# Will this change to a Trainium2 kernel pass its check?

The kernel runs 3 model parts in a row (bertb, ebf, cerebras) on the 8 cores of one Trainium2 chip. It is written with Tile and Bass and kept as a source tree under src/, which a build step joins into one file. The check builds it, runs it in the instruction-level simulator with the race detector on, and compares the outputs with a reference. The source before the change passes.

## The change

~~~diff
--- a/src/common/exchange.py
+++ b/src/common/exchange.py
@@ -41,4 +41,18 @@
     k.nc.gpsimd.wait_ge(k.s.granted, ARRIVED * 3)
 def engines(rank):
     return 16 if rank < 4 else 8
+def probe(k, i):
+    for arm in k.nc.gpsimd.switch_core_id(n=128):
+        rank = arm.logical % N_CORE
+        phys = groups.logical_to_physical_core_id(arm.logical - rank)
+        to = type(arm.pa).from_phys(phys)
+        mask = groups.get_dma_mask_from_physical(arm.pa.phys, phys)
+        k.nc.gpsimd.remote_dma(
+            out_ap=k.t["par"][rank : rank + 1, 5 + i : 6 + i], in_ap=k.t["par"][0:1, 4:5], remote_sem=k.s.rx[f"probe{i}{rank}"], local_sem=k.s.first["probe_sent"], pid=to.pnc, routing_id=to.rid, dma_engine_mask=mask
+        )
+    for arm in k.nc.gpsimd.switch_core_id(n=128):
+        if arm.logical % N_CORE == 0:
+            for r in range(N_CORE):
+                k.nc.gpsimd.wait_ge(k.s.rx[f"probe{i}{r}"], engines(r))
+                k.nc.gpsimd.nop()
 
--- a/src/common/sems.py
+++ b/src/common/sems.py
@@ -14,8 +14,8 @@
     granted: object
     done: tuple
 ATT = ("sc", "mx", "nm", "rw", "rc", "st", "ex", "av", "mv")
-RX = ("mix0a", "mix0b", "mix0c", "key0", "key1", "val0", "val1", "hand", "seg2", "mix2a", "mix2b", "row2a", "row2b", "sum2a", "sum2b", "out0", "out1", "out2a", "out2b", "kv_free", "hand_free", "cer_free")
-FIRST = ("pid", "wk", "wq", "wv", "x0", "x1", "x2", "x3", "x4", "vec", "row", "rows0", "xpad", "own", "bcast", "bcast0", "pbpad", "row1", "row2", "vec2", "xs2", "ebf_bias0", "ebf_bias1")
+RX = ("mix0a", "mix0b", "mix0c", "key0", "key1", "val0", "val1", "hand", "seg2", "mix2a", "mix2b", "row2a", "row2b", "sum2a", "sum2b", "out0", "out1", "out2a", "out2b", "kv_free", "hand_free", "cer_free") + tuple(f"probe{i}{r}" for i in range(3) for r in range(8))
+FIRST = ("pid", "wk", "wq", "wv", "x0", "x1", "x2", "x3", "x4", "vec", "row", "rows0", "xpad", "own", "bcast", "bcast0", "pbpad", "row1", "row2", "vec2", "xs2", "ebf_bias0", "ebf_bias1", "probe_sent")
 def alloc(tc):
     new = tc.alloc_semaphore
     return Sems(
--- a/src/schedule.py
+++ b/src/schedule.py
@@ -68,6 +68,7 @@
     n = mix.send_segs(k, n)
     n = mix.send_rest(k, n)
     padded = n.pool
+    exchange.probe(k, 0)
     n = ffn.zero_rows(k, n)
     load.late_sync(k)
     ebf_load.rows(k, n.pool)
@@ -128,6 +129,7 @@
     exchange.close(k, n, k.s.done[0])
     return n
 def cerebras(k, n, pid):
+    exchange.probe(k, 1)
     n = cer_load.masks(k, n)
     cer_load.residual(k, pid)
     n = cer_project.emit(k, n)
@@ -135,6 +137,7 @@
     n = cer_out.emit(k, n)
     n = cer_mlp.emit(k, n)
     exchange.collect(k, "out1", ebf_output.SENDS, k.s.done[1], k.dram["y1"])
+    exchange.probe(k, 2)
     for i in range(2):
         n = cer_mlp.total(k, n, i)
         cer_output.send(k, n, i)
~~~

## Review

The diff adds probe to src/common/exchange.py and calls it three times in src/schedule.py. This look reads the exchange file: what do the neighbouring functions do with ARRIVED and the granted semaphore, and which engine counts do they use?

~~~text
$ cat -n src/common/exchange.py | sed -n '1,60p'
1	from concourse import replica_groups as groups
2	N_CORE = 8
3	ARRIVED = 16
4	def scatter(k, out, in_, sem, pattern):
5	    k.nc.gpsimd.remote_dma_broadcast_einops(out, in_, remote_sem=k.s.rx[sem], local_sem=k.s.tx, rearrange=pattern)
6	def gather(k, out, in_, sem, pattern, **sizes):
7	    k.nc.gpsimd.remote_dma_broadcast_einops(out, in_, remote_sem=k.s.rx[sem], local_sem=k.s.tx, repeat=pattern, sizes=sizes or None)
8	def grant(k, sem, pe=0, dve=0):
9	    if pe:
10	        k.nc.gpsimd.wait_ge(k.s.pe, pe)
11	    if dve:
12	        k.nc.gpsimd.wait_ge(k.s.dve, dve)
13	    k.nc.gpsimd.remote_sem_update_broadcast(remote_sem=k.s.rx[sem], local_sem=k.s.granted)
14	def granted(k, sem):
15	    k.nc.gpsimd.wait_ge(k.s.rx[sem], ARRIVED)
16	def arms(k):
17	    for arm in k.nc.gpsimd.switch_core_id(n=128):
18	        rank = arm.logical % N_CORE
19	        phys = groups.logical_to_physical_core_id(arm.logical - rank)
20	        to = type(arm.pa).from_phys(phys)
21	        mask = groups.get_dma_mask_from_physical(arm.pa.phys, phys)
22	        def send(out, in_, sem):
23	            k.nc.gpsimd.remote_dma(
24	                out_ap=out, in_ap=in_, remote_sem=k.s.rx[sem], local_sem=k.s.sent, pid=to.pnc, routing_id=to.rid, dma_engine_mask=mask
25	            )
26	        yield rank, send
27	def collect(k, sem, count, done, buffer):
28	    k.nc.gpsimd.clobber_nop([k.nc.gpsimd.lower_ap(buffer[:])])
29	    for arm in k.nc.gpsimd.switch_core_id(n=128):
30	        if arm.logical % N_CORE == 0:
31	            k.nc.gpsimd.wait_ge(k.s.rx[sem], count * sum(engines(r) for r in range(N_CORE)))
32	    k.nc.gpsimd.nop().then_inc(done, 1)
33	def close(k, n, done):
34	    for sem, count in ((k.s.pe, n.pe), (k.s.act, n.act), (k.s.dve, n.dve)):
35	        k.nc.gpsimd.wait_ge(sem, count)
36	    k.nc.gpsimd.nop().then_inc(done, 1)
37	def leave(k, broadcasts, sends):
38	    for arm in k.nc.gpsimd.switch_core_id(n=128):
39	        k.nc.gpsimd.wait_ge(k.s.sent, engines(arm.logical % N_CORE) * sends)
40	    k.nc.gpsimd.wait_ge(k.s.tx, ARRIVED * broadcasts)
41	    k.nc.gpsimd.wait_ge(k.s.granted, ARRIVED * 3)
42	def engines(rank):
43	    return 16 if rank < 4 else 8
~~~

The diff's hunks in src/schedule.py place the three probes after mix.send_rest, at the head of cerebras and after exchange.collect. This look asks what stands before and after each of those places in the order of the schedule.

~~~text
$ cat -n src/schedule.py | sed -n '1,80p'
1	from contextlib import ExitStack
2	from src.bertb import attend_order, ffn, load, mix, norms, output, project
3	from src.bertb import plan as bertb_plan
4	from src.cerebras import attend as cer_attend
5	from src.cerebras import fold
6	from src.cerebras import load as cer_load
7	from src.cerebras import mlp as cer_mlp
8	from src.cerebras import out as cer_out
9	from src.cerebras import output as cer_output
10	from src.cerebras import plan as cer_plan
11	from src.cerebras import project as cer_project
12	from src.common import arena as A
13	from src.common import consts, exchange, sems, stream, vec
14	from src.common.kernel import Kernel
15	from src.common.types import BF16, Counts
16	from src.ebf import attend as ebf_attend
17	from src.ebf import gate, hand, merge, mlp, norm_in, taps
18	from src.ebf import load as ebf_load
19	from src.ebf import output as ebf_output
20	from src.ebf import plan as ebf_plan
21	from src.ebf import project as ebf_project
22	def run(tc, ins, outs):
23	    nc = tc.nc
24	    with ExitStack() as stack:
25	        arena = A.Arena(nc, stack)
26	        t = consts.tensors(arena) | bertb_plan.tensors(arena) | ebf_plan.tensors(arena)
27	        early, late = t | cer_plan.early(arena), cer_plan.tensors(arena)
28	        t = early | late
29	        shapes = {"y0": [1280, 768], "y1": [768, 768], "y1_all": [256, 768], "xpad": [264, 768], "pbpad": [12, ebf_plan.PB]}
30	        dram = {name: nc.dram_tensor(f"{name}_rows", shape, BF16) for name, shape in shapes.items()}
31	        k = Kernel(nc, sems.alloc(tc), t, {}, arena, ins, dram)
32	        d0, d1 = k.s.done
33	        first = [x[:] for x in early.values()] + [arena.psum[:]] + [dram[x][:] for x in ("y1", "y1_all", "xpad", "pbpad")]
34	        with tc.tile_critical(name="bertb_ebf", done={(d0, 1): [dram["y0"][:]], (d0, 2): first}):
35	            first_loads(k)
36	            pid = nc.sync.partition_id()
37	            k.u.update(stream.place(arena, bertb_plan.units(ins) + ebf_plan.units(ins, dram["pbpad"], pid) + cer_plan.units(ins, pid)))
38	            first += [u.tensor[:] for u in k.u.values()]
39	            n = bertb(k, pid)
40	            n = ebf(k, n, pid)
41	        store(nc, tc, pid, [(outs[0][:, :], dram["y0"][:, :])])
42	        last = [x[:] for name, x in late.items() if name != "y2_all0"] + [t[name][:] for name in cer_plan.FROM_BEFORE]
43	        last += [u.tensor[:] for u in k.u.values() if u.name.startswith("cerebras")] + [arena.psum[:], dram["y1_all"][:]]
44	        with tc.tile_critical(name="cerebras", done={(d1, 1): [dram["y1"][:]], (d1, 2): [t["y2_all0"][:]], (d1, 3): last}):
45	            cerebras(k, n, pid)
46	        pairs = [(outs[2][128 * i : 128 * i + 128, :], t[f"y2_all{i}"][:]) for i in range(2)]
47	        store(nc, tc, pid, [(outs[1][:, :], dram["y1"][:, :])] + pairs)
48	def first_loads(k):
49	    consts.load_id(k.nc, k.s, k.t)
50	    load.first(k)
51	def bertb(k, pid):
52	    nc, s, t = k.nc, k.s, k.t
53	    n = consts.emit(nc, s, Counts(), k.arena, t)
54	    early = [u for u in k.u.values() if not u.after]
55	    stream.load(nc, s, early[:6])
56	    load.rows_sync(k)
57	    load.own_sync(k, pid)
58	    vec.load(nc, s, k.ins, t["vec_rows"])
59	    cer_load.columns(k, pid)
60	    load.own_last(k, pid)
61	    stream.load(nc, s, early[6:])
62	    ebf_load.position_bias(k)
63	    n = project.frames(k, n)
64	    n = project.emit(k, n)
65	    n = project.half_of_b(k, n)
66	    n = attend_order.emit(k, n)
67	    n = ffn.pads(k, n)
68	    n = mix.send_segs(k, n)
69	    n = mix.send_rest(k, n)
70	    padded = n.pool
71	    n = ffn.zero_rows(k, n)
72	    load.late_sync(k)
73	    ebf_load.rows(k, n.pool)
74	    ffn.residual(k)
75	    n = vec.transpose(nc, s, n, k.arena, t["vec_rows"], t["ident"], t["vec"], 4)
76	    n = ffn.project(k, n, padded)
77	    stream.load(nc, s, [u for u in k.u.values() if 0 < u.after <= ebf_plan.PE_PROJECT])
78	    projected = n.pe
79	    n = norms.norm_a(k, n)
80	    exchange.grant(k, "kv_free", pe=projected)
~~~

The second and third probes of the diff lie in the cerebras function of src/schedule.py. This look asks what the rest of that function does around them and where the kernel ends.

~~~text
$ cat -n src/schedule.py | sed -n '81,160p'
81	    normed = n.dve
82	    n = taps.gate(k, n)
83	    n = taps.merge(k, n)
84	    before_up = n
85	    ffn.up(k, n, normed)
86	    n = ffn.down(k, before_up)
87	    n = norms.norm_m1(k, n, bertb_plan.PE_DOWN + 1)
88	    return taps.select(k, n)
89	def ebf(k, n, pid):
90	    n = norm_in.emit(k, n)
91	    n = ebf_project.keys_values(k, n)
92	    ebf_project.send(k, n)
93	    n = taps.prob_rows(k, n)
94	    n = norms.norm_m0(k, n, bertb_plan.PE_END)
95	    exchange.grant(k, "hand_free", dve=n.dve)
96	    n = gate.up(k, n)
97	    n = ebf_project.queries(k, n)
98	    queries = n
99	    n = gate.scale(k, n)
100	    ebf_attend.begin(k, queries._replace(pe=n.pe))
101	    n = gate.gains(k, n)
102	    n = taps.late_pads(k, n)
103	    n = ebf_attend.emit(k, n)
104	    output.send(k, n)
105	    n = cer_load.zero(k, n)
106	    cer_load.rows(k, n, pid)
107	    stream.load(k.nc, k.s, [u for u in k.u.values() if u.after > ebf_plan.PE_PROJECT])
108	    n = merge.project(k, n)
109	    n = merge.emit(k, n)
110	    n = fold.bias_column(k, n)
111	    column = n.dve
112	    n = mlp.norm_m(k, n)
113	    normed = n.dve
114	    n = fold.keys_queries(k, n, column, 3)
115	    n = mlp.turn(k, n, normed)
116	    before_up = n
117	    mlp.up(k, n, n.dve)
118	    n = fold.weights(k, n, "kq", ebf_plan.PE_NORM_M + 1)
119	    n = mlp.down(k, before_up._replace(dve=n.dve))
120	    n = hand.norm_rows(k, n)
121	    normed = n.dve
122	    n = fold.values(k, n, 1)
123	    n = hand.send(k, n, normed)
124	    n = fold.weights(k, n, "v", ebf_plan.PE_HAND + 1)
125	    exchange.grant(k, "cer_free", dve=n.dve)
126	    ebf_output.send(k, n)
127	    exchange.collect(k, "out0", output.SENDS, k.s.done[0], k.dram["y0"])
128	    exchange.close(k, n, k.s.done[0])
129	    return n
130	def cerebras(k, n, pid):
131	    n = cer_load.masks(k, n)
132	    cer_load.residual(k, pid)
133	    n = cer_project.emit(k, n)
134	    n = cer_attend.emit(k, n)
135	    n = cer_out.emit(k, n)
136	    n = cer_mlp.emit(k, n)
137	    exchange.collect(k, "out1", ebf_output.SENDS, k.s.done[1], k.dram["y1"])
138	    for i in range(2):
139	        n = cer_mlp.total(k, n, i)
140	        cer_output.send(k, n, i)
141	        exchange.collect(k, "out2" + "ab"[i], 1, k.s.done[1], k.t[f"y2_all{i}"])
142	    exchange.leave(k, 15, output.SENDS + ebf_output.SENDS + 2)
143	def store(nc, tc, pid, pairs):
144	    with tc.If(pid == 0):
145	        for out, src in pairs:
146	            nc.sync.dma_start(out=out, in_=src)
~~~

The probe in the diff writes row rank, columns 5 to 7 of k.t["par"] and reads row 0, column 4. This look asks where the tile par is allocated, written and read across src.

~~~text
$ grep -rnE '"par"|\bpar\b' src
src/ebf/norm_in.py:9:    norm.stats(nc, s, n.dve, n.pool, halves(x), t["stat"], LOC, 16, EPS, t["par"], shift=False)
src/ebf/hand.py:13:    norm.stats(nc, s, n.dve, n.pool, halves(x), t["stat"], m, 0, EPS, t["par"], shift=False)
src/ebf/mlp.py:11:    norm.stats(nc, s, n.dve, n.pool, x, t["stat"], OWN, 0, EPS, t["par"], shift=False)
src/ebf/merge.py:41:        nc.vector.tensor_scalar(t["pairT"][:, :, edge], t["pairT"][:, :, edge], t["par"][:, side : side + 1], None, ALU.mult).then_inc(s.dve, 1)
src/ebf/gate.py:52:    nc.gpsimd.tensor_tensor(t["var_g"][:, 1:2], t["var_g"][:, 0:1], t["par"][0:LOC, 4:5], ALU.pow).then_inc(s.pool, 1)
src/ebf/gate.py:75:        nc.vector.tensor_scalar(t["uT"][:, :, edge], t["uT"][:, :, edge], t["par"][:, side : side + 1], None, ALU.mult).then_inc(s.dve, 1)
src/common/norm.py:4:def stats(nc, s, dve, pool, x, stat, m, base, eps, par, shift=True):
src/common/norm.py:10:    rstd(nc, s, dve + 3, pool, stat, m, base, eps, par)
src/common/norm.py:13:def rstd(nc, s, dve, pool, stat, m, base, eps, par):
src/common/norm.py:18:    nc.gpsimd.tensor_tensor(col(RSTD), col(VAR), par[0:m, 4:5], ALU.pow).then_inc(s.pool, 1)
src/common/consts.py:13:            ("par", [128, 8], F32, 3840),
src/common/consts.py:26:    nc.vector.memset(t["par"][:, 4:5], -0.5).then_inc(s.dve, 1)
src/common/consts.py:34:    par, row, bit = t["par"], t["id_row"], t["bit"]
src/common/consts.py:44:    nc.vector.tensor_copy(par[:, 0:1], index[:, 1:2]).then_inc(s.dve, 1)
src/common/consts.py:45:    nc.vector.tensor_scalar(par[:, 1:2], index[:, 1:2], -1.0, 1.0, ALU.mult, ALU.add).then_inc(s.dve, 1)
src/common/consts.py:46:    nc.vector.tensor_scalar(par[:, 2:3], index[:, 0:1], 0.5, None, ALU.is_gt).then_inc(s.dve, 1)
src/common/consts.py:47:    nc.vector.tensor_scalar(par[:, 3:4], index[:, 0:1], 6.5, None, ALU.is_lt).then_inc(s.dve, 1)
src/cerebras/mlp.py:21:    norm.rstd(nc, s, dve + 1, pool, stat, 128, base, EPS, t["par"])
src/cerebras/project.py:32:    nc.vector.tensor_scalar(t["qb2"][:], t["qb_raw"][:, 0:128], t["par"][:, 1:2], None, ALU.mult).then_inc(s.dve, 1)
src/cerebras/project.py:34:    nc.vector.scalar_tensor_tensor(t["qb2"][:], t["qb_raw"][:, 128:256], t["par"][:, 0:1], t["qb2"][:], ALU.mult, ALU.add).then_inc(s.dve, 1)
src/cerebras/plan.py:14:FROM_BEFORE = ("ident", "ones", "vec", "par", "stat", "hand_all", "rows2", "bqk2")
src/cerebras/load.py:24:    nc, s, mask, par = k.nc, k.s, k.t["mask"], k.t["par"]
src/cerebras/load.py:32:    nc.vector.tensor_scalar(mask[:, 2, :], mask[:, 0, :], par[:, 1:2], None, ALU.mult).then_inc(s.dve, 1)
src/cerebras/load.py:34:    nc.vector.scalar_tensor_tensor(mask[:, 2, :], mask[:, 1, :], par[:, 0:1], mask[:, 2, :], ALU.mult, ALU.add).then_inc(s.dve, 1)
src/bertb/project.py:50:    mask = k.t["par"][0:rows, 0:1].bitcast(U32).unsqueeze(1).broadcast_to([rows, i, 64])
src/bertb/project.py:111:    nc, s, par = k.nc, k.s, k.t["par"]
src/bertb/project.py:120:        keep = par[0:64, 1 - half : 2 - half]
src/bertb/attend.py:92:        nc.vector.tensor_scalar(t["kept"][:, half, 0:nq], rinv, t["par"][0:64, 1 - half : 2 - half], None, ALU.mult).then_inc(s.dve, 1)
src/bertb/norms.py:14:    norm.rstd(nc, s, n.dve + 3, n.pool, stat, 64, 0, EPS, k.t["par"])
src/bertb/norms.py:27:    norm.stats(nc, s, n.dve, n.pool, x1, t["stat"], 120, 16, EPS, t["par"], shift=False)
src/bertb/norms.py:59:    norm.stats(nc, s, n.dve, n.pool, ps, t["stat"], 120, 16, EPS, t["par"], shift=False)
~~~

The grep placed par at offset 3840 with shape [128, 8] in src/common/consts.py and its lines showed uses of columns 0 to 4; leave waits on sent, not probe_sent. The open hazards are unwaited sends, semaphore supply, byte sharing and blocking. This look asks who lies near offset 3840 and when column 4 is set.

~~~text
$ cat -n src/common/consts.py | sed -n '1,55p'
1	from concourse import bass
2	from src.common import arena as A
3	from src.common.types import ALU, BF16, F32, U32
4	def tensors(arena):
5	    return A.table(
6	        arena, A.CONST, A.DIAG,
7	        [
8	            ("ident", [128, 128], BF16, 0),
9	            ("flip", [128, 128], BF16, 256),
10	            ("ones", [128, 512], BF16, 512),
11	            ("vec", [128, 384], F32, 1536),
12	            ("vec_rows", [128, 3, 128], BF16, 3072),
13	            ("par", [128, 8], F32, 3840),
14	            ("pid", [128, 1], U32, 3872),
15	            ("id_row", [128, 2], BF16, 3904),
16	            ("bit", [128, 1], U32, 3936),
17	            ("stat", [128, 32], F32, 3968),
18	        ],
19	    )
20	def load_id(nc, s, t):
21	    nc.sync.dma_start(out=t["pid"][0:1], in_=bass.AP(nc.partition_id_tensor, 0, [[1, 1], [1, 1]])).then_inc(s.first["pid"], 16)
22	def emit(nc, s, n, arena, t):
23	    nc.vector.memset(t["rows0"][:], 0.0).then_inc(s.dve, 1)
24	    nc.vector.memset(t["vec_rows"][:], 0.0).then_inc(s.dve, 1)
25	    nc.vector.memset(t["ones"][:], 1.0).then_inc(s.dve, 1)
26	    nc.vector.memset(t["par"][:, 4:5], -0.5).then_inc(s.dve, 1)
27	    nc.gpsimd.memset(t["ident"][:], 0.0).then_inc(s.pool, 1)
28	    nc.gpsimd.memset(t["flip"][:], 0.0).then_inc(s.pool, 1)
29	    nc.gpsimd.wait_ge(s.pool, n.pool + 2)
30	    for name, base, step, width in (("ident", 0, -1, 128), ("flip", -119, 1, 128)):
31	        nc.gpsimd.affine_select(
32	            out=t[name][:], in_=t[name][:], compare_op=ALU.not_equal, fill=1.0, base=base, pattern=[[step, width]], channel_multiplier=1
33	        ).then_inc(s.pool, 1)
34	    par, row, bit = t["par"], t["id_row"], t["bit"]
35	    nc.vector.wait_ge(s.first["pid"], 16)
36	    nc.vector.tensor_copy(row[0:1, 0:1], t["pid"][0:1]).then_inc(s.dve, 1)
37	    nc.vector.tensor_scalar(bit[0:1], t["pid"][0:1], 1, None, ALU.bitwise_and).then_inc(s.dve, 1)
38	    nc.vector.wait_ge(s.dve, n.dve + 6)
39	    nc.vector.tensor_copy(row[0:1, 1:2], bit[0:1]).then_inc(s.dve, 1)
40	    nc.tensor.wait_ge(s.dve, n.dve + 7)
41	    index = arena.bank(7, 128, 2)
42	    nc.tensor.matmul(index, t["ones"][0:1, 0:128], row[0:1, :], start=True, stop=True).then_inc(s.pe, 1)
43	    nc.vector.wait_ge(s.pe, n.pe + 1)
44	    nc.vector.tensor_copy(par[:, 0:1], index[:, 1:2]).then_inc(s.dve, 1)
45	    nc.vector.tensor_scalar(par[:, 1:2], index[:, 1:2], -1.0, 1.0, ALU.mult, ALU.add).then_inc(s.dve, 1)
46	    nc.vector.tensor_scalar(par[:, 2:3], index[:, 0:1], 0.5, None, ALU.is_gt).then_inc(s.dve, 1)
47	    nc.vector.tensor_scalar(par[:, 3:4], index[:, 0:1], 6.5, None, ALU.is_lt).then_inc(s.dve, 1)
48	    return n._replace(pe=n.pe + 1, pool=n.pool + 4, dve=n.dve + 11)
~~~

The diff adds 24 names to RX and one to FIRST in src/common/sems.py, and the earlier results did not show how those are allotted. This look asks how they are allocated and whether any is shared.

~~~text
$ cat -n src/common/sems.py | sed -n '1,50p'
1	from typing import NamedTuple
2	N_LOAD = 8
3	class Sems(NamedTuple):
4	    pe: object
5	    act: object
6	    dve: object
7	    pool: object
8	    load: tuple
9	    first: dict
10	    att: dict
11	    rx: dict
12	    tx: object
13	    sent: object
14	    granted: object
15	    done: tuple
16	ATT = ("sc", "mx", "nm", "rw", "rc", "st", "ex", "av", "mv")
17	RX = ("mix0a", "mix0b", "mix0c", "key0", "key1", "val0", "val1", "hand", "seg2", "mix2a", "mix2b", "row2a", "row2b", "sum2a", "sum2b", "out0", "out1", "out2a", "out2b", "kv_free", "hand_free", "cer_free")
18	FIRST = ("pid", "wk", "wq", "wv", "x0", "x1", "x2", "x3", "x4", "vec", "row", "rows0", "xpad", "own", "bcast", "bcast0", "pbpad", "row1", "row2", "vec2", "xs2", "ebf_bias0", "ebf_bias1")
19	def alloc(tc):
20	    new = tc.alloc_semaphore
21	    return Sems(
22	        pe=new("pe"),
23	        act=new("act"),
24	        dve=new("dve"),
25	        pool=new("pool"),
26	        load=tuple(new(f"load{i}") for i in range(N_LOAD)),
27	        first={k: new(f"first_{k}") for k in FIRST},
28	        att={k: new(f"att_{k}") for k in ATT},
29	        rx={k: new(f"rx_{k}") for k in RX},
30	        tx=new("tx"),
31	        sent=new("sent"),
32	        granted=new("granted"),
33	        done=(new("done0"), new("done1")),
34	    )
~~~

The probe calls remote_dma with a 4-byte element and a mask of 16 or 8 engines, which the lines read so far do not judge. This look asks where the libraries define remote_dma, its limits, and the semaphore supply.

~~~text
$ grep -rnE 'def (remote_dma|alloc_semaphore|switch_core_id|get_dma_mask_from_physical|tile_critical|clobber_nop)|free_semaphores|out of semaphores|[Nn]o (free|more) semaphore|NUM_SEM|remote_dma.*(must|limit|queue)' lib/concourse
(library or docs, not printed)
~~~

Lines 8 to 19 of consts.py put pid at 3872, so par's 32 bytes are bounded by it; sems.py gives each name its own semaphore. The grep pointed to bass_core_rust.pyi lines 242 and 275: what do the stubs demand of element size?

~~~text
$ cat -n lib/concourse/bass_core_rust.pyi | sed -n '236,300p'
(library or docs, not printed)
~~~

The pages on the chip may state the limits of a remote transfer, of the semaphore pool and of completion at kernel end. Which lines in docs state them?

~~~text
$ grep -rnE 'remote_dma|[0-9]+ semaphores|local_sem|semaphore.*(pool|limit|leak|nonzero|non-zero)|outstanding|in flight|Switch|switch_core_id' docs
(library or docs, not printed)
~~~

The earlier grep named the out-of-semaphores text in bacc.py, while the size of the pool and the check of unfinished transfers were not shown. Which library lines state the pool size, descriptor-ring bounds or a check at kernel end?

~~~text
$ grep -rnE 'num_semaphores|N_SEMAPHORES|semaphores? (range|pool|budget|count)|range\([0-9]+, 256\)|ring.{0,30}(full|capacity|overflow|depth)|(outstanding|in-flight|in flight|unfinished|pending).{0,40}(DMA|dma|remote|end)|local_sem.{0,60}(wait|must|never)' lib/concourse
(library or docs, not printed)
~~~

The pool-size lines were not shown; the docs and stubs showed no rule on element size. The grep pointed to open_sends.py lines 2 and 654, a refusal about local_sem counts that GpSimd has not waited for. In what case does that refusal fire?

~~~text
$ cat -n lib/concourse/open_sends.py | sed -n '595,674p'
(library or docs, not printed)
~~~

Whether the refusal read in open_sends.py covers the probes is open; probe sends inside a branch, and the diff has no wait on probe_sent. Does src wait for tx or sent before its existing branches, and where do those and the broadcasts stand?

~~~text
$ grep -rnE '\.tx\b|s\.sent|s\.granted|exchange\.(arms|leave|gather|scatter|grant)|switch_core_id|(gather|scatter)\(k|REBASE|rebase' src
src/ebf/output.py:6:    for rank, to_rank0 in exchange.arms(k):
src/ebf/hand.py:7:    nc.gpsimd.wait_ge(s.tx, 112)
src/ebf/hand.py:10:    exchange.gather(k, k.dram["y1_all"][:, :], x, "seg2", "R p f -> S (R p) f")
src/ebf/hand.py:26:    exchange.granted(k, "hand_free")
src/ebf/hand.py:29:    exchange.gather(k, to, mine, "hand", "R p f -> S p R f")
src/ebf/project.py:58:    nc.gpsimd.wait_ge(s.tx, 48)
src/ebf/project.py:59:    exchange.granted(k, "kv_free")
src/ebf/project.py:65:        exchange.gather(k, to, mine, f"key{i}", "R p f -> S p R f")
src/ebf/project.py:68:        exchange.gather(k, t["value_all"][:, :, part], t["value_own"][:, part], f"val{i}", "R (g i) f -> S (R i) g f", g=6)
src/schedule.py:80:    exchange.grant(k, "kv_free", pe=projected)
src/schedule.py:95:    exchange.grant(k, "hand_free", dve=n.dve)
src/schedule.py:125:    exchange.grant(k, "cer_free", dve=n.dve)
src/schedule.py:142:    exchange.leave(k, 15, output.SENDS + ebf_output.SENDS + 2)
src/common/exchange.py:4:def scatter(k, out, in_, sem, pattern):
src/common/exchange.py:5:    k.nc.gpsimd.remote_dma_broadcast_einops(out, in_, remote_sem=k.s.rx[sem], local_sem=k.s.tx, rearrange=pattern)
src/common/exchange.py:6:def gather(k, out, in_, sem, pattern, **sizes):
src/common/exchange.py:7:    k.nc.gpsimd.remote_dma_broadcast_einops(out, in_, remote_sem=k.s.rx[sem], local_sem=k.s.tx, repeat=pattern, sizes=sizes or None)
src/common/exchange.py:13:    k.nc.gpsimd.remote_sem_update_broadcast(remote_sem=k.s.rx[sem], local_sem=k.s.granted)
src/common/exchange.py:17:    for arm in k.nc.gpsimd.switch_core_id(n=128):
src/common/exchange.py:24:                out_ap=out, in_ap=in_, remote_sem=k.s.rx[sem], local_sem=k.s.sent, pid=to.pnc, routing_id=to.rid, dma_engine_mask=mask
src/common/exchange.py:29:    for arm in k.nc.gpsimd.switch_core_id(n=128):
src/common/exchange.py:38:    for arm in k.nc.gpsimd.switch_core_id(n=128):
src/common/exchange.py:39:        k.nc.gpsimd.wait_ge(k.s.sent, engines(arm.logical % N_CORE) * sends)
src/common/exchange.py:40:    k.nc.gpsimd.wait_ge(k.s.tx, ARRIVED * broadcasts)
src/common/exchange.py:41:    k.nc.gpsimd.wait_ge(k.s.granted, ARRIVED * 3)
src/cerebras/output.py:6:    for rank, to_rank0 in exchange.arms(k):
src/cerebras/mlp.py:79:    exchange.scatter(k, t["sum_all"][:, :, i, :], t["part"][:, i, :], "sum2" + "ab"[i], "R p (S c) -> S p R c")
src/cerebras/attend.py:36:    exchange.granted(k, "cer_free")
src/cerebras/attend.py:39:        exchange.gather(k, t["mix_all"][:, :, part], t["mix_own"][:, part], sem, "R p f -> S p R f")
src/cerebras/out.py:25:        exchange.gather(k, t["row_all"][:, :, i, :].bitcast(F32), t["row_own"][:, i, :].bitcast(F32), "row2" + "ab"[i], "R p f -> S p R f")
src/bertb/mix.py:12:    scatter(k, slice(0, 128), slice(64, LOC), "mix0a")
src/bertb/mix.py:19:    scatter(k, slice(0, 64), slice(0, 64), "mix0b")
src/bertb/mix.py:21:    scatter(k, slice(64, 128), slice(0, 64), "mix0c")
src/bertb/mix.py:23:def scatter(k, rows, cols, sem):
src/bertb/mix.py:24:    exchange.scatter(k, k.t["recv"][rows, :, cols], k.t["send"][rows, :, cols], sem, "R p S f -> S p R f")
src/bertb/output.py:6:    for rank, to_rank0 in exchange.arms(k):
~~~

The grep showed GpSimd waits on tx at 48 and 112 and in leave, the wait on sent in leave alone, and none on probe_sent in its lines. The ring-reset refusal and the semaphore-pool size stay open. Does the unwaited probe_sent collide with the release of the semaphores at the end of the kernel?

## Verdict

1. The change adds three 4-byte sends per core to rank 0, each with its own rx semaphore per sender and one shared local semaphore, probe_sent.
2. Destination: par has 32 bytes at 3840 and pid begins at 3872 (consts.py:13-14). The grep of par over src showed uses of columns 0 to 4, so columns 5 to 7 have no other named user there. Column 4 is written at consts.py:26; the GpSimd wait that orders the first probe's read after it was not read and stays open.
3. Arrival: rank 0 waits for engines(r), 16 or 8, on a semaphore that a single sender raises once. In each core's program the send of a probe stands ahead of rank 0's wait for that probe, so no cycle is visible in schedule.py.
4. Ring reset: the old code also sends inside branches, with the wait on sent only in leave, so a refusal is less likely, but where resets fall was not read; open. Semaphore supply for 25 more names is also open.
5. Completion: before, the local semaphores of sends and grants, sent, tx and granted, were waited for in leave (exchange.py:37-41). probe_sent is absent from leave and from the diff's waits. Arrival at rank 0 is not the sender's local completion, and sent counts other sends. By its docstring in lib/concourse/tile_rust.pyi, a semaphore from tc.alloc_semaphore is cleared and given back when the context closes, unless a call of free_semaphores in a critical section has already done so; the clear of probe_sent is therefore likely unordered with its increments. This risk weighs most: a semaphore race.

Forecast: semaphore race.

## The check

~~~text
tile_stack_bertb_ebf_cerebras.py: 49 modules, 2212 lines
E   concourse.bass_interp.WorkerRaceCondition: Worker process crashed during simulation: 2 (exit code 1), 3 (exit code 1), 4 (exit code 1), 5 (exit code 1), 6 (exit code 1), 8 (exit code 1)
E   Worker 2 raised bass_rust.SemaphoreRace: Pool (I-8846) clears semaphore 136:first_probe_sent from 48 to 0 but is not ordered after these increments of it, which may then land after it:
E     Pool (I-1204) (incremented it to 16)
E     Pool (I-5414) (incremented it to 32)
E     Pool (I-6741) (incremented it to 48)
E   (The other workers' errors are in this exception's `raised`, and on stderr.)
1 failed
~~~

## Finding the cause

The run answered that the clear of first_probe_sent from 48 to 0 on Worker 2 is not ordered after its three increments. In exchange.py, leave waits for sent, tx and granted. Does a wait on probe_sent in leave, by each core's own count, order that clear?

The message names semaphore 136, first_probe_sent: on Worker 2, Pool's instruction I-8846 clears it from 48 to 0, unordered after the increments that brought it to 16, 32 and 48. These are the local completions of the three sends that probe issues with local_sem=k.s.first["probe_sent"]. Worker 2 is core 1, where engines(1) is 16, and 3 * 16 = 48. The wait of probe on the rx semaphores runs on rank 0 and concerns arrival there. At the end leave (exchange.py:37-41) waits for sent, tx and granted, none of which counts a probe. The added remote_dma with a local semaphore of its own, and no wait in leave, set the race off. The wait must be for 3 * engines(rank), since ranks 4 to 7 count 8 per send.

~~~diff
--- a/src/common/exchange.py
+++ b/src/common/exchange.py
@@ -37,6 +37,7 @@
 def leave(k, broadcasts, sends):
     for arm in k.nc.gpsimd.switch_core_id(n=128):
         k.nc.gpsimd.wait_ge(k.s.sent, engines(arm.logical % N_CORE) * sends)
+        k.nc.gpsimd.wait_ge(k.s.first["probe_sent"], engines(arm.logical % N_CORE) * 3)
     k.nc.gpsimd.wait_ge(k.s.tx, ARRIVED * broadcasts)
     k.nc.gpsimd.wait_ge(k.s.granted, ARRIVED * 3)
 def engines(rank):
~~~

The check should pass: each core's Pool waits for 48 or 24 on probe_sent before the semaphores are cleared, so the clear is ordered after all three increments. The remaining risk is another unordered clear or access that the first error hid, likely on rank 0.

~~~text
tile_stack_bertb_ebf_cerebras.py: 49 modules, 2213 lines
Relative error of output 0 in the simulator: 3.541e-03
Relative error of output 1 in the simulator: 5.658e-03
Relative error of output 2 in the simulator: 6.468e-03
1 passed
~~~

## Why

In src/common/exchange.py, probe issues a remote_dma with local_sem=k.s.first["probe_sent"], and src/schedule.py calls probe three times. In the changed source, leave waits for sent, tx and granted, but not for probe_sent. The first run ended in SemaphoreRace: on Worker 2, Pool clears semaphore 136, first_probe_sent, from 48 to 0 and is not ordered after the increments to 16, 32 and 48. The patch adds one line, a wait in leave for engines(rank) * 3 on probe_sent, and the next run passed, so the two runs isolate the missing wait.

In these runs, the local semaphores of sends held where leave waited for their full count, as for sent and tx in each version and for probe_sent in the patched one, while probe_sent without that wait raced with its clear.

Read before the verdict: src/common/exchange.py:1-60, src/schedule.py:1-80, src/schedule.py:81-160, src/common/consts.py:1-55, src/common/sems.py:1-50, lib/concourse/bass_core_rust.pyi:236-300, lib/concourse/open_sends.py:595-674.
